# Will this change to a Trainium2 kernel pass its check?

The kernel runs 3 model parts in a row (wan, longf, mobilellm) on the 8 cores of one Trainium2 chip. It is written with Tile and Bass and kept as a source tree under src/, which a build step joins into one file. The check builds it, runs it in the instruction-level simulator with the race detector on, and compares the outputs with a reference. The source before the change passes.

## The change

~~~diff
--- a/src/common/consts.py
+++ b/src/common/consts.py
@@ -5,7 +5,7 @@
     ("ident", [128, 128], BF), ("ident_f", [128, 128], F32), ("ones_sq", [128, 128], BF),
     ("eps6", [128, 1], F32), ("eps5", [128, 1], F32), ("pick", [72, 9], F32), ("halves", [96, 24], F32), ("heat", [128, 512], BF), ("lower", [128, 128], BF), ("upper", [128, 128], BF),
 ]
-NEG = -1e30
+NEG = -(2.0 ** 100)
 def pick_table():
     out = np.zeros((2, 8, 9, 9), np.float32)
     for t in range(2):
--- a/src/common/exchange.py
+++ b/src/common/exchange.py
@@ -21,13 +21,14 @@
 @contextmanager
 def swap(kit, pairs):
     outs = [dst for dst, _ in pairs]
-    with kit.tc.collective(replica_groups=GROUPS, shared_outs=outs, sems=1, alternate_barrier_sems=True, stream="pair") as cc:
+    with kit.tc.collective(replica_groups=GROUPS, shared_outs=outs, sems=len(pairs), alternate_barrier_sems=True, stream="pair") as cc:
         yield
         for arm in kit.tc.SwitchCoreId([POOL], n=128):
             peer = get_hbm_peer(arm.pa)
-            for dst, src in pairs:
-                cc.remote_dma(dst, src, remote_sem=cc.sems[0], pid=peer.peer_pid, routing_id=peer.peer_routing_id, dma_engine_mask=peer.peer_dma_mask)
-        cc.wait_inc(cc.sems[0], 16 * len(pairs), acquire=outs)
+            for (dst, src), sem in zip(pairs, cc.sems):
+                cc.remote_dma(dst, src, remote_sem=sem, pid=peer.peer_pid, routing_id=peer.peer_routing_id, dma_engine_mask=peer.peer_dma_mask)
+        for dst, sem in zip(outs, cc.sems):
+            cc.wait_inc(sem, 16, acquire=[dst])
 def to_rank0(arm):
     zero = logical_to_physical_core_id(arm.logical - arm.logical % CORES, arm.node_id_4)
     where = CoreAddress.from_physical(zero)
--- a/src/longf/project.py
+++ b/src/longf/project.py
@@ -1,12 +1,14 @@
 from src.common.base import ACT
 from src.common.lines import section
 from src.common.rows import pad, token_major
+from src.common.warm import warm
 from src.longf import config as C
 def run(kit):
     nc, sb = kit.nc, kit.sb
     with section(kit, "longf projections") as s:
         pe, dve, act = s.pe, s.dve, s.act
         w = s.weights("l_qkv")
+        warm(kit, s, 7, 14)
         pad(s, dve, sb["l_mix_all"])
         for f in range(C.KT):
             tokens = dve.did(nc.vector.tensor_copy(sb["l_xt"][:, f, :, :], token_major(sb["l_x"][:])[:, f, :, :]))
@@ -35,6 +37,6 @@
             free[i] = dve.did(nc.vector.tensor_copy(sb["l_v"][:, i, :], p))
         s.keep("l_qkv")
         s.finish(dve, sb["l_v"], sb["l_xt"], kit.ps[2], kit.ps[3])
-        s.finish(pe, sb["l_x"], sb["l_xt"], sb["ones_sq"], sb["l_brow"])
+        s.finish(pe, sb["heat"], sb["ident"], sb["l_x"], sb["l_xt"], sb["ones_sq"], sb["l_brow"])
         s.finish(act, sb["l_vecs"], sb["l_bq"])
 
--- a/src/wan/attention.py
+++ b/src/wan/attention.py
@@ -1,6 +1,7 @@
 from src.common.attend import Attend, Unit
 from src.common.exchange import scatter
 from src.common.lines import section
+from src.common.warm import warm
 from src.wan import config as C
 HEAT = ((6, 4), (7, 4), (6, 3))
 def unit(kit, s, n):
@@ -21,6 +22,7 @@
     sb = kit.sb
     with scatter(kit, [(sb[f"mix_all{h}"][:], sb[f"mix{h}"][:]) for h in range(C.HEADS)], "R p S j -> S p R j"):
         with section(kit, "wan attention") as s:
+            warm(kit, s, 6, 10)
             pipe = Attend(kit, s, [unit(kit, s, n) for n in range(C.HEADS * C.TILES)], True, lambda n: 6 + n % 2, HEAT)
             pipe.run()
             pipe.finish(sb["q_t"], sb["k_own"], sb["k_oth"], sb["v_own"], sb["v_oth"])
~~~

## Review

The diff changes swap in src/common/exchange.py from one semaphore to one per pair, adds two warm calls, and changes NEG. This look, from the names in the diff, asks where swap, warm and NEG are used or defined in src/, so that each changed place can be followed to its readers.

~~~text
$ grep -rnE '\bswap\(|warm\(|\bwarm\b|\bNEG\b|"heat"|scatter\(' src
src/wan/down.py:16:    with swap(kit, [(sb[f"part{half}_oth"][:], sb[f"part{half}"][:])]):
src/wan/norm.py:4:from src.common.warm import warm
src/wan/norm.py:34:            warm(kit, s, 2, 8)
src/wan/norm.py:47:            s.finish(s.pe, sb["heat"], kit.ps[1])
src/wan/norm.py:74:        warm(kit, s, 4, 14)
src/wan/norm.py:85:        s.finish(pe, sb["x_half0"], sb["x_half1"], sb["ident"], sb["halves"], sb["mod_a_rows"], sb["heat"], kit.ps[2])
src/wan/cross.py:3:from src.common.warm import warm
src/wan/cross.py:82:        warm(kit, s, 4, 8)
src/wan/cross.py:91:        warm(kit, s, 7, 3)
src/wan/cross.py:95:        warm(kit, s, 6, 3)
src/wan/cross.py:100:        s.finish(s.pe, sb["memkv_all"], sb["p2"], sb["p2_t"], sb["heat"], *(sb[f"q2_t{c}"] for c in range(3)))
src/wan/cross_output.py:5:from src.common.warm import warm
src/wan/cross_output.py:11:    with swap(kit, [(sb[f"h2_oth{c}"][:], sb[f"h2{c}"][:]) for c in range(3)]):
src/wan/cross_output.py:15:            warm(kit, s, 6, 8)
src/wan/cross_output.py:47:            s.finish(pe, *(sb[f"cmix{c}"] for c in range(3)), sb["brow"], sb["ones_sq"], sb["x2_h"], sb["ident"], sb["heat"])
src/wan/attention.py:22:    with scatter(kit, [(sb[f"mix_all{h}"][:], sb[f"mix{h}"][:]) for h in range(C.HEADS)], "R p S j -> S p R j"):
src/wan/ffn.py:56:    with swap(kit, [(sb[f"part{half}_oth"][:], sb[f"part{half}"][:])]):
src/wan/qkv.py:97:    with swap(kit, [(sb["k_oth"][:], sb["k_own"][:]), (sb["v_oth"][:], sb["v_own"][:])]):
src/mobilellm/down.py:9:    with scatter(kit, [(dst[j], sb[f"m_part{j}"][:].rearrange("p s m u -> p s (m u)")) for j in range(3)], "R p S f -> S p R f"):
src/mobilellm/output.py:6:from src.common.warm import warm
src/mobilellm/output.py:15:            warm(kit, s, 6, 22)
src/mobilellm/output.py:26:            warm(kit, s, 6, 5)
src/mobilellm/output.py:41:            s.finish(pe, sb["m_mix_all"], sb["m_h"], sb["ident"], sb["heat"], kit.ps[3])
src/mobilellm/total.py:4:from src.common.warm import warm
src/mobilellm/total.py:9:        warm(kit, s, 6, 14)
src/mobilellm/total.py:23:        s.finish(pe, sb["ident"], sb["heat"], kit.ps[3])
src/mobilellm/project.py:4:from src.common.warm import warm
src/mobilellm/project.py:23:        warm(kit, s, 7, 30)
src/mobilellm/project.py:54:        warm(kit, s, 7, 3)
src/mobilellm/project.py:67:        s.finish(pe, sb["m_xt"], sb["m_wqkv"], sb["m_rot"], sb["ident"], sb["heat"], kit.ps[3])
src/mobilellm/rows.py:6:from src.common.warm import warm
src/mobilellm/rows.py:17:            warm(kit, s, 6, 16)
src/mobilellm/rows.py:29:            warm(kit, s, 6, 16)
src/mobilellm/rows.py:44:            s.finish(pe, sb["m_mix_all"], sb["m_h"], sb["ident"], sb["heat"], kit.ps[3])
src/mobilellm/rows.py:50:        warm(kit, s, 4, 20)
src/mobilellm/rows.py:69:        s.finish(pe, sb["heat"], kit.ps[2], sb["ident"], sb["m_wffn"], sb["m_ht"])
src/mobilellm/rows.py:73:    with scatter(kit, [(dst[j], sb[f"m_part{j}"][:].rearrange("p s m u -> p s (m u)")) for j in range(3)], "R p S f -> S p R f"):
src/mobilellm/up.py:3:from src.common.warm import warm
src/mobilellm/up.py:10:        warm(kit, s, 4, 22)
src/mobilellm/up.py:29:        s.finish(pe, sb["heat"], kit.ps[2], sb["ident"], sb["m_wffn"], sb["m_ht"])
(72 lines in all)
~~~

The grep showed swap used in wan/qkv.py line 97, wan/down.py, wan/ffn.py and wan/cross_output.py; the printed list stopped at 40 of 72 lines, so NEG and the definition of warm remain unseen. This look opens the hunk file src/common/exchange.py and asks what stream "pair", the sems and the acquire meant before the change.

~~~text
$ cat -n src/common/exchange.py | sed -n '1,75p'
1	from contextlib import contextmanager
2	from concourse.libnrt import CoreAddress
3	from concourse.replica_groups import get_dma_mask_from_physical, get_hbm_peer, logical_to_physical_core_id
4	from src.common.base import CORES, GROUPS, POOL, SP
5	STREAMS = 3
6	SLOTS = 32
7	@contextmanager
8	def broadcast(kit, pairs, **word):
9	    kit.turn += 1
10	    outs = [dst for dst, _ in pairs]
11	    sems = SLOTS if kit.turn == 1 else len(pairs)
12	    with kit.tc.collective(replica_groups=GROUPS, shared_outs=outs, sems=sems, stream=f"chip{kit.turn % STREAMS}") as cc:
13	        yield
14	        incs = [cc.remote_dma_broadcast_einops(dst, src, remote_sem=sem, **word) for (dst, src), sem in zip(pairs, cc.sems)]
15	        for dst, sem, inc in zip(outs, cc.sems, incs):
16	            cc.wait_inc(sem, inc, acquire=[dst])
17	def gather(kit, pairs, pattern):
18	    return broadcast(kit, pairs, repeat=pattern)
19	def scatter(kit, pairs, pattern):
20	    return broadcast(kit, pairs, rearrange=pattern)
21	@contextmanager
22	def swap(kit, pairs):
23	    outs = [dst for dst, _ in pairs]
24	    with kit.tc.collective(replica_groups=GROUPS, shared_outs=outs, sems=1, alternate_barrier_sems=True, stream="pair") as cc:
25	        yield
26	        for arm in kit.tc.SwitchCoreId([POOL], n=128):
27	            peer = get_hbm_peer(arm.pa)
28	            for dst, src in pairs:
29	                cc.remote_dma(dst, src, remote_sem=cc.sems[0], pid=peer.peer_pid, routing_id=peer.peer_routing_id, dma_engine_mask=peer.peer_dma_mask)
30	        cc.wait_inc(cc.sems[0], 16 * len(pairs), acquire=outs)
31	def to_rank0(arm):
32	    zero = logical_to_physical_core_id(arm.logical - arm.logical % CORES, arm.node_id_4)
33	    where = CoreAddress.from_physical(zero)
34	    return dict(pid=where.pnc, routing_id=where.rid, dma_engine_mask=get_dma_mask_from_physical(arm.pa.phys, zero))
35	def arrivals_at_rank0():
36	    masks = [get_dma_mask_from_physical(logical_to_physical_core_id(r, 0), logical_to_physical_core_id(0, 0)) for r in range(1, CORES)]
37	    return sum(bin(m).count("1") for m in masks)
38	@contextmanager
39	def collect(kit, wholes, parts):
40	    kit.collected += 1
41	    with kit.tc.collective(replica_groups=GROUPS, shared_outs=wholes, sems=len(wholes), alternate_barrier_sems=True, stream=f"rank0-{kit.collected}") as cc:
42	        yield
43	        for arm in kit.tc.SwitchCoreId([POOL], n=128):
44	            me = arm.logical % CORES
45	            for sem, pairs in zip(cc.sems, parts(me) if me else ()):
46	                for dst, src in pairs:
47	                    cc.remote_dma(dst, src, remote_sem=sem, **to_rank0(arm))
48	            if not me:
49	                cc.wait_entry_barrier(synchronizes=[])
50	                for whole, sem, pairs in zip(wholes, cc.sems, parts(1)):
51	                    cc.wait_inc(sem, arrivals_at_rank0() * len(pairs), acquire=[whole])
52	def on_rank0(kit, body):
53	    for arm in kit.tc.SwitchCoreId([SP], n=128):
54	        if arm.logical % CORES == 0:
55	            body(kit.nc.sync)
~~~

Lines 22 to 30 show one semaphore counted to 16 per pair under stream "pair"; broadcast at line 11 requests SLOTS on its first turn and len(pairs) on later ones. This look asks, from the keywords sems, stream and alternate_barrier_sems of line 24, where the library allocates and reuses them.

~~~text
$ grep -rnE 'alternate_barrier_sems|_streams?\b|def collective|def wait_inc|def wait_entry_barrier|def remote_dma\b|class \w*Collective' lib/concourse
(library or docs, not printed)
~~~

The grep pointed to lib/concourse/tile.py line 603, class TileCollectiveContext, whose text at line 619 concerns contexts alike in groups, stream and alternate_barrier_sems, which share something, and line 727, wait_inc. This look reads there and asks whether contexts of unlike semaphore counts, 2, 1 and 3 here, may share one key.

~~~text
$ cat -n lib/concourse/tile.py | sed -n '603,682p'
(library or docs, not printed)
~~~

Lines 604 to 627 of tile.py showed that semaphores are slots of a ring, that a ready signal waits, among other things, for the arrivals announced up to then on the slots it takes, save those that the previous collective with its token settled, and that collectives of two streams on the same groups are ordered by a slot or kept semaphore that both take and by DMA queues in common; unlike counts per key are not forbidden there. This look asks how large the ring is and how sems advances it.

~~~text
$ grep -rnE 'ring slot|slots? of the ring|collective_ring|_collective_(sems|slots|next)|num_collective|collective_sem|ring of collective|max_collective|next_slot' lib/concourse/tile.py
(library or docs, not printed)
~~~

The printed source lines so far do not show the body of the warm helper or the users of NEG, since the first grep was cut at 40 of 72 lines. This look, from the hunks of consts.py and the two warm calls, asks where warm and NEG are defined and which lines read NEG.

~~~text
$ grep -rnE 'def warm|\bNEG\b|def (section|finish|keep|weights)\b|kit\.ps\[?|ps = |HEAT' src/common
src/common/warm.py:1:def warm(kit, s, bank, count):
src/common/arena.py:55:        self.ps = [ctx.enter_context(nc.psum_tensor(f"ps{i}", [128, 1024], F32)) for i in range(4)]
src/common/lines.py:14:        self.kit, self.done, self.loaded, self.read, self.groups = kit, {}, {}, {}, {}
src/common/lines.py:17:    def finish(self, line, *tensors, n=None):
src/common/lines.py:27:    def weights(self, name, line=None):
src/common/lines.py:52:    def keep(self, *names):
src/common/lines.py:69:def section(kit, name):
src/common/rows.py:16:        s.finish(line, dst, kit.ps[banks[j] // 2])
src/common/consts.py:8:NEG = -1e30
src/common/consts.py:29:        for name, op, sign, fill in (("ident", ALU.is_equal, 1, 0.0), ("ident_f", ALU.is_equal, 1, 0.0), ("lower", ALU.is_ge, 1, NEG), ("upper", ALU.is_ge, -1, NEG)):
src/common/attend.py:120:    def finish(self, *read):
src/common/attend.py:122:        s.finish(s.dve, kit.sb["att_stat"], kit.sb["diag"], *kit.ps, kit.sb["ident"], kit.sb["prob_t"])
src/common/attend.py:123:        s.finish(s.act, kit.sb["prob"], kit.sb["prob_t"], *kit.ps)
~~~

The ring look pointed to tile.py lines 2111 to 2151 and a default of 8 but did not print the slot rule or the kernel's value; the second showed lines.py holds section, finish and keep, and warm.py line 1 takes bank and count. This look asks how lines.py orders engines inside a section, and what finish does.

~~~text
$ cat -n src/common/lines.py | sed -n '1,80p'
1	from contextlib import contextmanager
2	class Line:
3	    def __init__(self, engine, sem):
4	        self.engine, self.sem, self.n = engine, sem, 0
5	    def did(self, inst, by=1):
6	        inst.then_inc(self.sem, by)
7	        self.n += by
8	        return self.n
9	    def after(self, line, n=None):
10	        self.engine.wait_ge(line.sem, line.n if n is None else n)
11	class Section:
12	    def __init__(self, kit):
13	        nc, sem = kit.nc, kit.sems
14	        self.kit, self.done, self.loaded, self.read, self.groups = kit, {}, {}, {}, {}
15	        self.pe, self.dve, self.act = Line(nc.tensor, sem["pe"]), Line(nc.vector, sem["dve"]), Line(nc.scalar, sem["act"])
16	        self.pool, self.sp = Line(nc.gpsimd, sem["pool"]), Line(nc.sync, sem["sp"])
17	    def finish(self, line, *tensors, n=None):
18	        self.done.setdefault((line.sem, line.n if n is None else n), []).extend(t[:] for t in tensors)
19	    def load(self, group, tensor, parts, engine=None):
20	        engine = engine or self.kit.nc.sync
21	        sem = self.kit.sems[group]
22	        entry = self.groups.setdefault(group, [sem, 0, []])
23	        for dst, src in parts:
24	            engine.dma_start(out=dst, in_=src).then_inc(sem, 16)
25	            entry[1] += 16
26	        entry[2].append(tensor)
27	    def weights(self, name, line=None):
28	        stream = self.kit.stream
29	        slot = stream.slot(name)
30	        if slot in self.loaded:
31	            (line or self.pe).engine.wait_ge(stream.sems[slot], self.loaded[slot])
32	        return stream.get(name)
33	    def drop(self, name, line=None, n=None, hold=False):
34	        stream, line = self.kit.stream, line or self.pe
35	        self.read[stream.slot(name)] = (line, line.n if n is None else n)
36	        stream.release(name)
37	        if not hold:
38	            self.refill()
39	    def refill(self, line=None, n=None, upto=None):
40	        stream = self.kit.stream
41	        if line:
42	            self.sp.after(line, n)
43	        while (slot := stream.free(upto)) is not None:
44	            if slot in self.read:
45	                self.sp.after(*self.read[slot])
46	            self.loaded[slot] = stream.issue(self.loaded.get(slot, 0))
47	    def prefetch(self, count):
48	        stream = self.kit.stream
49	        for _ in range(count):
50	            slot = stream.free(None)
51	            self.loaded[slot] = stream.issue()
52	    def keep(self, *names):
53	        stream = self.kit.stream
54	        for name in names:
55	            self.read[stream.slot(name)] = (self.pe, self.pe.n)
56	    def close(self):
57	        stream = self.kit.stream
58	        for slot, (line, n) in self.read.items():
59	            if slot not in self.loaded:
60	                self.finish(line, stream.slots[slot], n=n)
61	        for line in (self.pe, self.dve, self.act, self.pool, self.sp):
62	            if line.n:
63	                self.done.setdefault((line.sem, line.n), [])
64	        for sem, n, tensors in self.groups.values():
65	            self.done.setdefault((sem, n), []).extend(t[:] for t in tensors)
66	        for slot, n in self.loaded.items():
67	            self.done.setdefault((stream.sems[slot], n), []).append(stream.slots[slot][:])
68	@contextmanager
69	def section(kit, name):
70	    s = Section(kit)
71	    with kit.tc.tile_critical(name=name, done=s.done):
72	        yield s
73	        s.close()
~~~

Lines 5 to 10 of lines.py showed that did raises a line's semaphore and after makes an engine wait for a count of another line, and line 18 that finish lists tensors under one engine's count at the call, or under a given n. This look follows the added warm call in wan/attention.py into the Attend pipe and asks when bank 6 is first written, and whether heat is finished.

~~~text
$ cat -n src/common/attend.py | sed -n '46,125p'
46	            act.after(self.s.pe, self.turned[n - 3])
47	        if n >= 4:
48	            act.after(self.s.dve, self.ready[n - 4])
49	        scale = 1.0 if u.scale is None else u.scale
50	        self.exped[n] = act.did(act.engine.activation(self.prob(n), self.scores_at(n)[:, 0:u.width], ACT.Exp, scale=scale, bias=self.column(n, 0), accum_out=self.column(n, 1)))
51	    def prob(self, n):
52	        return self.kit.sb["prob"][:, n % 3, 0:self.units[n].width]
53	    def diagonal(self, n):
54	        dve = self.s.dve
55	        dve.after(self.s.act, self.exped[n])
56	        if n >= 3:
57	            dve.after(self.s.pe, self.turned[n - 3])
58	        dve.did(dve.engine.reciprocal(out=self.column(n, 2), in_=self.column(n, 1)))
59	        dve.after(dve)
60	        diag = self.kit.sb["diag"][:, n % 3, :]
61	        self.ready[n] = dve.did(dve.engine.tensor_scalar(out=diag, in0=self.kit.sb["ident"][:], scalar1=self.column(n, 2), scalar2=None, op0=ALU.mult))
62	    def turn(self, n):
63	        pe, act, dve, u = self.s.pe, self.s.act, self.s.dve, self.units[n]
64	        pe.after(dve, self.ready[n])
65	        back = 1 if self.wide else 2
66	        if n >= back:
67	            for line, count in self.emptied[n - back]:
68	                pe.after(line, count)
69	        t, prob, ends = self.turned_at(n), self.prob(n), {}
70	        for b in range(u.width // 128):
71	            last = pe.engine.matmul(t[:, b * 128:(b + 1) * 128], lhsT=prob[:, b * 128:(b + 1) * 128], rhs=self.kit.sb["diag"][:, n % 3, :], start=True, stop=True)
72	            if b == 3:
73	                ends[512] = pe.did(last)
74	        ends[u.width] = self.turned[n] = ends.get(u.width) or pe.did(last)
75	        out = self.kit.sb["prob_t"][:, n % 3, 0:u.width]
76	        split = [(act, 0, 512), (dve, 512, 1024)] if self.wide and n % 2 else [(act, 0, u.width)]
77	        self.emptied[n] = []
78	        for line, lo, hi in split:
79	            if n >= 3:
80	                line.after(pe, self.mixed[n - 3])
81	            line.after(pe, ends[hi])
82	            copy = line.engine.activation(out[:, lo:hi], t[:, lo:hi], ACT.Copy) if line is act else line.engine.tensor_copy(out[:, lo:hi], t[:, lo:hi])
83	            self.emptied[n].append((line, line.did(copy)))
84	    def mix(self, n):
85	        pe, u = self.s.pe, self.units[n]
86	        bank = self.out_bank(n)
87	        if bank in self.freed:
88	            pe.after(self.s.dve, self.freed[bank])
89	        for line, count in self.emptied[n]:
90	            pe.after(line, count)
91	        blocks = len(u.values)
92	        for b, v in enumerate(u.values):
93	            rhs = self.kit.sb["prob_t"][:, n % 3, b * 128:(b + 1) * 128]
94	            last = pe.engine.matmul(u.out, lhsT=v, rhs=rhs, start=b == 0, stop=b == blocks - 1)
95	        self.mixed[n] = pe.did(last)
96	        if u.store:
97	            self.s.dve.after(pe, self.mixed[n])
98	            self.freed[bank] = u.store(self.s.dve)
99	    def run(self):
100	        last = len(self.units) - 1
101	        self.s.act.engine.preload_act_table_set(EXP_SET)
102	        for n in range(last + 4):
103	            for m in ([n] if self.wide else [0, 1] if n == 0 else [n + 1]):
104	                if m <= last:
105	                    self.scores(m)
106	            if n == 0:
107	                self.s.refill(self.s.pe, self.scored[0], self.upto)
108	            if n < len(self.heat):
109	                warm(self.kit, self.s, *self.heat[n])
110	            if 0 <= n - 1 <= last:
111	                self.exp(n - 1)
112	            if 0 <= n - 2 <= last:
113	                self.diagonal(n - 2)
114	            if n <= last:
115	                self.top(n)
116	            if 0 <= n - 2 <= last:
117	                self.turn(n - 2)
118	            if 0 <= n - 3 <= last:
119	                self.mix(n - 3)
120	    def finish(self, *read):
121	        kit, s = self.kit, self.s
122	        s.finish(s.dve, kit.sb["att_stat"], kit.sb["diag"], *kit.ps, kit.sb["ident"], kit.sb["prob_t"])
123	        s.finish(s.act, kit.sb["prob"], kit.sb["prob_t"], *kit.ps)
124	        s.finish(s.pe, kit.sb["prob"], kit.sb["ident"], kit.sb["prob_t"], kit.sb["heat"], *read)
~~~

Line 124 of attend.py lists heat under PE, and lines 118 and 119 put the first bank-6 mix at n=3, in PE order after the added warm; ordering at section entry is still unread. This look prints src/longf/project.py, the other file of the added warm, and asks who uses bank 7 there and which finishes exist.

~~~text
$ grep -rnE . src/longf/project.py
1:from src.common.base import ACT
2:from src.common.lines import section
3:from src.common.rows import pad, token_major
4:from src.longf import config as C
5:def run(kit):
6:    nc, sb = kit.nc, kit.sb
7:    with section(kit, "longf projections") as s:
8:        pe, dve, act = s.pe, s.dve, s.act
9:        w = s.weights("l_qkv")
10:        pad(s, dve, sb["l_mix_all"])
11:        for f in range(C.KT):
12:            tokens = dve.did(nc.vector.tensor_copy(sb["l_xt"][:, f, :, :], token_major(sb["l_x"][:])[:, f, :, :]))
13:        for half in range(2):
14:            for a, name in enumerate(("l_k", "l_q")):
15:                p = kit.bank(2 * a + half)[:, 0:320]
16:                for f in range(C.KT):
17:                    last = nc.tensor.matmul(p, lhsT=w[:, f, 1 - a, :], rhs=sb["l_x"][:, 4 * half:4 * half + 4, f, :], start=f == 0, stop=f == C.KT - 1)
18:                act.after(pe, pe.did(last))
19:                if not half and not a:
20:                    s.refill(pe)
21:                out, bias = sb[name][:, 320 * half:320 * half + 320], sb["l_vecs"][:, 1 - a:2 - a]
22:                act.did(nc.scalar.activation(out, p, ACT.Identity, scale=C.SCALE if a else 1.0, bias=bias if not a else sb["l_bq"][:]))
23:                s.finish(act, sb[name], kit.ps[a])
24:        pe.after(dve, tokens)
25:        free = {}
26:        for i in range(C.TILES):
27:            p = kit.bank(4 + i % 4)[:, 0:128]
28:            if i >= 4:
29:                pe.after(dve, free[i - 4])
30:            nc.tensor.matmul(p, lhsT=sb["ones_sq"][64:65, :], rhs=sb["l_brow"][64:65, 0:128], start=True, stop=False)
31:            x = sb["l_xt"][:].rearrange("p f r u -> p f (r u)")
32:            for f in range(C.KT):
33:                last = nc.tensor.matmul(p, lhsT=x[:, f, 128 * i:128 * i + 128], rhs=w[:, f, 2, :], start=False, stop=f == C.KT - 1)
34:            dve.after(pe, pe.did(last))
35:            free[i] = dve.did(nc.vector.tensor_copy(sb["l_v"][:, i, :], p))
36:        s.keep("l_qkv")
37:        s.finish(dve, sb["l_v"], sb["l_xt"], kit.ps[2], kit.ps[3])
38:        s.finish(pe, sb["l_x"], sb["l_xt"], sb["ones_sq"], sb["l_brow"])
39:        s.finish(act, sb["l_vecs"], sb["l_bq"])
~~~

Project.py lines 26 to 35 first write bank 7 at i=3 on PE, which follows the added warm in the same queue, and DVE at line 37 finishes ps[3]. The grep for ring terms had pointed to tile.py 2111 to 2151; this look asks how slots are taken and when the ring refuses a request.

~~~text
$ cat -n lib/concourse/tile.py | sed -n '2110,2175p'
(library or docs, not printed)
~~~

Lines 2124 to 2153 of tile.py advance the ring by the count, and the assertion there refuses a holder's wait on a slot if that holder is marked as overlapping or if a later holder, not on another path, has been awaited; a wait marks such later holders as overlapping. This look follows the two-pair swap at src/wan/qkv.py line 97, named by the first grep, and asks what writes the sources and what runs while it is open.

~~~text
$ cat -n src/wan/qkv.py | sed -n '56,112p'
56	        with section(kit, "wan keys") as s:
57	            rotated(kit, s, "k", KEYS, "g_k")
58	            memkv.turn_memory(kit, s)
59	            memkv.keys(kit, s, kit.bank(7)[:, 0:C.G])
60	            p = kit.bank(0)[0:9, 0:128]
61	            s.pe.after(s.act)
62	            s.pe.did(nc.tensor.transpose(p, sb["ssq"][:], sb["ident_f"][:]))
63	            s.dve.after(s.pe)
64	            s.dve.did(nc.vector.tensor_copy(sb["sum_row"][:], p))
65	            s.finish(s.dve, sb["sum_row"], kit.ps[0])
66	            s.finish(s.pe, sb["ssq"], sb["ident_f"], sb["ident"])
67	def values(kit):
68	    nc, sb = kit.nc, kit.sb
69	    with section(kit, "wan values") as s:
70	        free = {}
71	        for i in range(C.TILES):
72	            p = kit.bank(4 + i % 2)[:, 0:C.G]
73	            if i >= 2:
74	                s.pe.after(s.act, free[i - 2])
75	            s.act.after(s.pe, project(kit, s, "v", i, p))
76	            free[i] = s.act.did(nc.scalar.activation(sb["v_own"][:, i, :], p, ACT.Copy))
77	        s.finish(s.act, sb["v_own"], kit.ps[2])
78	        memkv.values(kit, s, kit.bank(6)[:, 0:C.G])
79	        s.finish(s.act, sb["memkv"], kit.ps[3])
80	        s.finish(s.pe, sb["h_t0"], sb["h_t1"], sb["ones_sq"], sb["brow_g"], sb["mem_t"])
81	def diagonal(kit, s, out, column):
82	    return s.dve.did(kit.nc.vector.tensor_scalar(out=out, in0=kit.sb["ident"][:], scalar1=column, scalar2=None, op0=ALU.mult))
83	def feature_major(kit, s, which, name, first_bank, ready):
84	    nc, sb, (pe, dve, act) = kit.nc, kit.sb, (s.pe, s.dve, s.act)
85	    for h in range(C.HEADS):
86	        p = kit.bank(first_bank + h)
87	        for i in range(C.TILES):
88	            if h == 0:
89	                pe.after(dve, ready[i])
90	            last = nc.tensor.matmul(p[:, i * 128:(i + 1) * 128], lhsT=sb["rot"][:, which, i, h * 128:(h + 1) * 128], rhs=sb["diag8"][:, 4 * which + i, :], start=True, stop=True)
91	        line = dve if h == 1 else act
92	        line.after(pe, pe.did(last))
93	        line.did(nc.scalar.activation(sb[name][:, h, :], p, ACT.Copy) if line is act else nc.vector.tensor_copy(sb[name][:, h, :], p))
94	        s.finish(line, sb[name], kit.ps[(first_bank + h) // 2])
95	def turned_keys(kit):
96	    nc, sb = kit.nc, kit.sb
97	    with swap(kit, [(sb["k_oth"][:], sb["k_own"][:]), (sb["v_oth"][:], sb["v_own"][:])]):
98	        with section(kit, "wan keys turned") as s:
99	            psum = kit.bank(7)[:, 0:9]
100	            s.pe.did(nc.tensor.matmul(psum, lhsT=sb["sum_rows"][:], rhs=sb["pick"][:], start=True, stop=True))
101	            s.act.after(s.pe)
102	            rsqrt(s, sb["rstd"][:], psum, "eps6", 1.0 / C.D)
103	            s.dve.after(s.act)
104	            ready = [diagonal(kit, s, sb["diag8"][:, 4 + i, :], sb["rstd"][:, 4 + i:5 + i]) for i in range(C.TILES)]
105	            feature_major(kit, s, KEYS, "k_own", 0, ready)
106	            s.dve.did(nc.vector.tensor_scalar(out=sb["rstd"][:, 0:4], in0=sb["rstd"][:, 0:4], scalar1=C.SCALE, scalar2=None, op0=ALU.mult))
107	            s.finish(s.dve, sb["diag8"], sb["rstd"])
108	            s.finish(s.act, sb["eps6"], kit.ps[3])
109	            s.finish(s.pe, sb["rot"], sb["sum_rows"], sb["pick"], sb["ident"])
110	def turned_queries(kit):
111	    nc, sb = kit.nc, kit.sb
112	    with memkv.share(kit):
~~~

Qkv.py lines 105, 76 and 77 show the sources k_own and v_own being written and finished, and line 108 finishing bank 7 by ACT. Still unseen are the warm body, the life of heat, and the mask users of NEG from the consts.py hunk; this look asks for those lines in src/common.

~~~text
$ grep -rnE 'heat|NEG|lower|upper|for _ in range\(count|sem_count|def bank|kit\.bank\(bank|pe\.did|self\.sb|matmul\(' src/common
src/common/warm.py:2:    for _ in range(count):
src/common/warm.py:3:        kit.nc.tensor.matmul(kit.bank(bank), lhsT=kit.sb["ident"][:], rhs=kit.sb["heat"][:], start=True, stop=True)
src/common/base.py:19:        self.sb, self.stream, self.turn, self.collected = None, None, 0, 0
src/common/base.py:20:    def bank(self, b):
src/common/base.py:24:    def bank16(self, b):
src/common/lines.py:49:        for _ in range(count):
src/common/rows.py:13:        line.after(pe, pe.did(last))
src/common/consts.py:6:    ("eps6", [128, 1], F32), ("eps5", [128, 1], F32), ("pick", [72, 9], F32), ("halves", [96, 24], F32), ("heat", [128, 512], BF), ("lower", [128, 128], BF), ("upper", [128, 128], BF),
src/common/consts.py:8:NEG = -1e30
src/common/consts.py:27:        fills = (("heat", 0.5), ("ident", 1.0), ("ident_f", 1.0), ("lower", 0.0), ("upper", 0.0), ("ones_sq", 1.0), ("eps6", 1e-6), ("eps5", 1e-5))
src/common/consts.py:29:        for name, op, sign, fill in (("ident", ALU.is_equal, 1, 0.0), ("ident_f", ALU.is_equal, 1, 0.0), ("lower", ALU.is_ge, 1, NEG), ("upper", ALU.is_ge, -1, NEG)):
src/common/consts.py:33:        for name in ("ones_sq", "heat", "eps6", "eps5"):
src/common/attend.py:8:    def __init__(self, kit, s, units, wide, out_bank, heat=(), upto=None):
src/common/attend.py:10:        self.kit, self.s, self.units, self.wide, self.out_bank, self.heat = kit, s, units, wide, out_bank, heat
src/common/attend.py:26:            last = pe.engine.matmul(p[:, at:at + width], lhsT=u.q, rhs=k, start=True, stop=not masks)
src/common/attend.py:28:                last = pe.engine.matmul(p[:, 128 * b:128 * b + 128], lhsT=self.kit.sb["ident"][:], rhs=self.kit.sb[m][:], start=False, stop=j == len(masks) - 1)
src/common/attend.py:30:        self.scored[n] = pe.did(last)
src/common/attend.py:71:            last = pe.engine.matmul(t[:, b * 128:(b + 1) * 128], lhsT=prob[:, b * 128:(b + 1) * 128], rhs=self.kit.sb["diag"][:, n % 3, :], start=True, stop=True)
src/common/attend.py:73:                ends[512] = pe.did(last)
src/common/attend.py:74:        ends[u.width] = self.turned[n] = ends.get(u.width) or pe.did(last)
src/common/attend.py:94:            last = pe.engine.matmul(u.out, lhsT=v, rhs=rhs, start=b == 0, stop=b == blocks - 1)
src/common/attend.py:95:        self.mixed[n] = pe.did(last)
src/common/attend.py:108:            if n < len(self.heat):
src/common/attend.py:109:                warm(self.kit, self.s, *self.heat[n])
src/common/attend.py:124:        s.finish(s.pe, kit.sb["prob"], kit.sb["ident"], kit.sb["prob_t"], kit.sb["heat"], *read)
~~~

The result showed that warm is a loop of start/stop matmuls from ident and heat with no increment, that heat sits in the constants table with ident, and that NEG masks are added to scores through ident at attend.py line 28. How long heat keeps its memory and the configured ring size were not shown. The question for the check: does the changed kernel pass?

## Verdict

1. The change gives each pair in swap its own semaphore, adds warm matmuls to bank 6 (wan attention) and bank 7 (longf projections), and makes NEG -2^100.
2. Semaphores: exchange.py line 30 waited for 16 per pair on one slot for all outputs. Each slot now has one send and a wait of 16 acquiring its destination. tile.py lines 604 to 627 hold a ready signal until the arrivals announced up to then on the taken slots, by whichever stream, have landed, save those that the previous collective with its token settled; lines 2137 to 2153 refuse some waits on a slot with two holders. The ring size was not read, so that refusal stays open, likely harmless since the waits close each swap.
3. Banks: warm.py line 3 starts and stops each matmul. On the same PE queue, project.py lines 27 to 33 restart bank 7 at i=3, and attend.py line 94 restarts bank 6 at the first mix. Earlier readers of ps[3] in wan values and wan keys turned are finished at qkv.py lines 79 and 108; the entry wait of the critical section was not read, and likely covers PE's first warm.
4. Release: warm makes no increment, but later counted PE matmuls follow it. attend.py line 124 finishes heat and ident; the changed longf finish adds both. The memory of heat in longf was not read, and is likely permanent.
5. NEG is finite and its magnitude is a power of two; it is added at attend.py line 28 before Exp, so masked terms likely stay zero.
6. The ring weighs most; it likely comes out clean, so the kernel passes.

Forecast: passes.

## The check

~~~text
tile_stack_wan_longf_mobilellm.py: 49 modules, 2096 lines
Relative error of output 0 in the simulator: 2.557e-03
Relative error of output 1 in the simulator: 4.776e-03
Relative error of output 2 in the simulator: 6.052e-03
1 passed
~~~

## What the pass rests on

The run passed with errors of 2.557e-03, 4.776e-03 and 6.052e-03, so the changed swap is sound as run. Its safety rests on each wait naming the semaphore its own send raises. The earlier grep for wait_inc pointed to tile.py line 727; this look asks what wait_inc checks at the build and which later instructions wait.

~~~text
$ cat -n lib/concourse/tile.py | sed -n '727,806p'
(library or docs, not printed)
~~~

Lines 737 to 782 of tile.py showed that, for a semaphore that is not a kept one and without block_collective, the marker is not executed as a wait; an access that this core makes later to a buffer in acquire waits for the announced arrivals, and so do some other instructions that the docstring lists. This look asks where the simulator raises RaceCondition or SemaphoreRace and which conditions bring each one.

~~~text
$ grep -rnE 'SemaphoreRace|RaceCondition|race_detector\b.*(def|class)|never (announced|awaited)|without a wait_inc|no wait_inc' lib/concourse
(library or docs, not printed)
~~~

The grep placed the exceptions in race_detector.pyi lines 41 to 54, and line 141 names RaceCondition once more. This look reads lines 56 to 135, ahead of that line, and asks whether a remote write is held against a reader whose wait counts another semaphore.

~~~text
$ cat -n lib/concourse/race_detector.pyi | sed -n '56,135p'
(library or docs, not printed)
~~~

The earlier grep left open whether a build check refuses a send whose arrivals are not announced. From the send in exchange.py and the announcements in tile.py, this look asks which assertions or messages in tile.py concern slots signalled but not awaited, or outputs not acquired.

~~~text
$ grep -rnE 'not awaited|unawaited|never awaited|has no wait|not acquired|unannounced|announce[sd]? |shared_outs' lib/concourse/tile.py
(library or docs, not printed)
~~~

Neither result settles the question: the stub lines hold no rule for a reader that waits on another semaphore, and the grep printed a refusal about kept semaphores but none that names a ring slot left unannounced. This patch removes the waits for the second and later pairs while their sends stay. What does the run report for the buffers left unguarded?

In swap each destination is acquired on the semaphore that its own send raises, so a reader of v_oth or of a later h2_oth starts after that send has arrived. The patch counts 16 on the first semaphore alone and acquires every destination on it. The first arrival then stands for all of them, and nothing orders the remote writes of the second and third sends before the local reads. The kernel should build and run, and the race detector should likely report an unordered remote write and local read, likely of v_oth in wan attention.

~~~diff
--- a/src/common/exchange.py
+++ b/src/common/exchange.py
@@ -27,8 +27,7 @@
             peer = get_hbm_peer(arm.pa)
             for (dst, src), sem in zip(pairs, cc.sems):
                 cc.remote_dma(dst, src, remote_sem=sem, pid=peer.peer_pid, routing_id=peer.peer_routing_id, dma_engine_mask=peer.peer_dma_mask)
-        for dst, sem in zip(outs, cc.sems):
-            cc.wait_inc(sem, 16, acquire=[dst])
+        cc.wait_inc(cc.sems[0], 16, acquire=outs)
 def to_rank0(arm):
     zero = logical_to_physical_core_id(arm.logical - arm.logical % CORES, arm.node_id_4)
     where = CoreAddress.from_physical(zero)
~~~

The build succeeds and the run ends with a data race: RaceCondition between a peer's remote DMA write and a local read of v_oth, whose own semaphore is no longer awaited.

~~~text
tile_stack_wan_longf_mobilellm.py: 49 modules, 2095 lines
E   concourse.bass_interp.WorkerRaceCondition: Worker process crashed during simulation: 1 (exit code 1), 2 (exit code 1), 3 (exit code 1), 4 (exit code 1), 5 (exit code 1), 6 (exit code 1), 7 (exit code 1), 8 (exit code 1)
E   Worker 1 raised bass_rust.RaceCondition: Multi-core race on timed_kernel/v_oth_122: prior op issued by core 1, current op issued by core 0 (detected on core 0)
E   READ(timed_kernel/v_oth_122) without proper synchronization with prior op WRITE(timed_kernel/v_oth_122) that updates collective_3_88 to 16, but this READ only waited on collective_3_88 >= 0.
E   Prior Instruction I-1204 :  PL RemoteDMAHostgenTriggerAnt out=[dt.bfloat16@timed_kernel/v_oth_122_set:[[1536, 128], [1, 1536]]] in=[dt.bfloat16@timed_kernel/v_own_192_set:[[1536, 128], [1, 1536]]] local_sem_update=SyncUpdate(sync_type='semaphore', id=166, ant_name='DMAHOSTGEN0_88', update_mode='sem-add-imm', update_value=16, update_reg=None) dma_engine_masks=[65535] alu_ops=[0] n_srcs=[1] n_dsts=[1] dst_core_ids=[4] dst_routing_ids=[0] dst_write_sems=[137] dst_write_sem_names=['collective_3_88'] src_core_ids=[256] src_read_sems=[256] src_read_sem_names=['']  layer=timed_kernel
E   Current Instruction I-1635 :  PE Matmult out=[dt.float32@ps3_set:[[1024, 128], [1, 128]]] in=[dt.bfloat16@timed_kernel/prob_t_147_set+512:[[3072, 128], [1, 128]], dt.bfloat16@timed_kernel/v_oth_122_set:[[1536, 128], [1, 128]]] start_tensor_calc=False stop_tensor_calc=False tile_size=(128, 128) tile_position=(0, 0)  layer=timed_kernel
E   Prior WRITE AP: PhysicalAccessPattern(ap=[[1536, 128], [1, 1536]], offset=0, dtype=dt.bfloat16, dynamic_ap_info=None, memref='timed_kernel/v_oth_122', memsetref='timed_kernel/v_oth_122_set', shape_register=None, bass_ap=None)
E   Current READ AP: PhysicalAccessPattern(ap=[[1536, 128], [1, 128]], offset=0, dtype=dt.bfloat16, dynamic_ap_info=None, memref='timed_kernel/v_oth_122', memsetref='timed_kernel/v_oth_122_set', shape_register=None, bass_ap=None)
E   Shadow view of prior WRITE:773
E   Shadow view of current READ:803
E   Prior Instruction Traceback:
E     File "test_sim_stack_wan_longf_mobilellm.py", line 1161, in test_tile_stack_wan_longf_mobilellm
E       _rtest()
E     File "test_sim_stack_wan_longf_mobilellm.py", line 867, in test_tile_stack_wan_longf_mobilellm
E       _ret = tile_stack_wan_longf_mobilellm_kernel(tc, ins, outs)
E     File "src/main.py:7, in tile_stack_wan_longf_mobilellm_kernel
E       schedule__run(tc, ins, outs)
E     File "src/schedule.py:117, in schedule__run
E       schedule__wan_layer(kit)
E     File "src/schedule.py:49, in schedule__wan_layer
E       wan_qkv__turned_keys(kit)
E     File "src/wan/qkv.py:97, in wan_qkv__turned_keys
E       with common_exchange__swap(kit, [(sb["k_oth"][:], sb["k_own"][:]), (sb["v_oth"][:], sb["v_own"][:])]):
E     File "lib/python3.13/contextlib.py", line 148, in __exit__
E     File "src/common/exchange.py:29, in common_exchange__swap
E       cc.remote_dma(dst, src, remote_sem=sem, pid=peer.peer_pid, routing_id=peer.peer_routing_id, dma_engine_mask=peer.peer_dma_mask)
E     File "concourse/tile.py", line 1128, in remote_dma
E   Current Instruction Traceback:
E     File "test_sim_stack_wan_longf_mobilellm.py", line 1161, in test_tile_stack_wan_longf_mobilellm
E       _rtest()
E     File "test_sim_stack_wan_longf_mobilellm.py", line 867, in test_tile_stack_wan_longf_mobilellm
E       _ret = tile_stack_wan_longf_mobilellm_kernel(tc, ins, outs)
E     File "src/main.py:7, in tile_stack_wan_longf_mobilellm_kernel
E       schedule__run(tc, ins, outs)
E     File "src/schedule.py:117, in schedule__run
E       schedule__wan_layer(kit)
E     File "src/schedule.py:53, in schedule__wan_layer
E       wan_attention__run(kit)
E     File "src/wan/attention.py:27, in wan_attention__run
...
E     File "src/common/attend.py:94, in mix
E       last = pe.engine.matmul(u.out, lhsT=v, rhs=rhs, start=b == 0, stop=b == blocks - 1)
E   caused by RuntimeError: in instruction I-1635: OpDebugInfo(OpDebugInfoData { op_name: None, tensorizer_id: None, filename: Some("tile_stack_wan_longf_mobilellm.py"), lineno: Some(433), bass_funcname: Some("common_attend__Attend.mix"), kernel_name: Some("test_tile_stack_wan_longf_mobilellm:timed_kernel"), 
E   (The other workers' errors are in this exception's `raised`, and on stderr.)
1 failed
~~~

## Why

In src/common/exchange.py, the changed swap sends each pair on its own semaphore and announces 16 on that same semaphore, acquiring the pair's destination there; this version passed. With the announcement cut to 16 on the first semaphore, still acquiring every destination, the run ended in RaceCondition: the peer's write of v_oth, sent by the swap in wan/qkv.py, raised collective_3_88 to 16, while the matmul at attend.py line 94 had waited on it only for 0 or more. These runs do not isolate the added warm matmuls, the ring slots or the new NEG. Swap held where the announced counts included the send into each acquired buffer, as 16 times len(pairs) on one semaphore or 16 on each, and failed where v_oth was acquired on a count that left out its own send.

Read before the verdict: src/common/exchange.py:1-75, lib/concourse/tile.py:603-682, src/common/lines.py:1-80, src/common/attend.py:46-125, lib/concourse/tile.py:2110-2175, src/wan/qkv.py:56-112.
